# Will this change to a Trainium2 kernel pass its check?

The kernel runs 4 model parts in a row (aimv2, gmlpb, mamba370, rnnt) on the 8 cores of one Trainium2 chip. It is written with Tile and Bass and kept as a source tree under src/, which a build step joins into one file. The check builds it, runs it in the instruction-level simulator with the race detector on, and compares the outputs with a reference. The source before the change passes.

## The change

~~~diff
--- a/src/aimv2/dense.py
+++ b/src/aimv2/dense.py
@@ -60,7 +60,7 @@
         for _ in range(2):
             turned = turn.copy(nc.vector, k.dve)
         k.stream.issue("mwo01")
-        last = warm(k, k.bank[4], 8)
+        last = warm(k, k.bank[4], 18)
         finished(k, ["wposT", "bank0", "bank1"], turned, (k.pe, last))
         finished(k, "bank2", (k.act, done[2]), (k.pe, last))
 
--- a/src/aimv2/project.py
+++ b/src/aimv2/project.py
@@ -1,6 +1,7 @@
 from src.common.dims import ABC, ACT, ALU, D, F32
 from src.common.flips import flip, flip_out
 from src.common.norms import rstd
+from src.common.section import finished
 def project(k):
     nc, pe, dve = k.nc, k.pe, k.dve
     x0, x1 = k["x1_0"], k["x1_1"]
@@ -47,6 +48,7 @@
     act.hold(nc.vector, ready)
     c = dve(nc.vector.scalar_tensor_tensor(h1[:], x1[:], st[:, 5:6], k["gm_1"][:], ALU.mult, ALU.mult))
     dve.hold(nc.tensor, c)
+    finished(k, ["xo_0", "xo_1", "gm_0", "gm_1"], (dve, c))
     view, c = flip(k, k.bank[0], h1[:], 128, 4)
     pe.hold(nc.vector, c)
     for n in range(2):
--- a/src/common/exchange.py
+++ b/src/common/exchange.py
@@ -1,11 +1,9 @@
 def send(k, *moves):
     with k.tc.collective(replica_groups=[list(range(8))], shared_outs=[m[0] for m in moves], sems=len(moves)) as cc:
-        counts = []
         for sem, (out, src, pattern) in zip(cc.sems, moves):
             pattern, *sizes = pattern.split(";")
             how = "rearrange" if "S" in pattern.split("->")[0] else "repeat"
             sizes = {name: int(n) for name, n in (s.split("=") for s in sizes)}
-            counts.append(cc.remote_dma_broadcast_einops(out, src, remote_sem=sem, sizes=sizes or None, **{how: pattern}))
-        for sem, count, (out, _, _) in zip(cc.sems, counts, moves):
+            count = cc.remote_dma_broadcast_einops(out, src, remote_sem=sem, sizes=sizes or None, **{how: pattern})
             cc.wait_inc(sem, count, acquire=[out])
 
--- a/src/common/kit.py
+++ b/src/common/kit.py
@@ -17,10 +17,11 @@
         self.arena = Arena(tc.nc)
         self.bank = Banks(self)
         self.plan = {n: p for plan in plans for n, p in plan.items()}
-        self.kept, self.used, self.loose = {}, None, set()
+        self.kept, self.used = {}, None
         self.pe, self.act, self.dve, self.pool = self.engine_lanes = [Lane(tc, n) for n in ("pe", "act", "dve", "pool")]
         self.io = [Lane(tc, f"io{i}") for i in range(11)]
         self.lanes = [*self.engine_lanes, *self.io]
+        self.loose = set(self.io)
     def place(self, name, offset, shape, dtype=BF16):
         t = self.kept[name] = self.arena.place(name, offset, shape, dtype)
         if self.used is not None:
--- a/src/common/outputs.py
+++ b/src/common/outputs.py
@@ -1,25 +1,29 @@
 from src.common import exchange
 from src.common.dims import A, AB, ABC, BF16, CORES, D, SEQ
+def on_first(k):
+    return k.tc.If(k.nc.sync.partition_id() == 0)
 def gather(k, *sources):
     out = [k.nc.dram_tensor(name, [CORES, *t.shape], BF16) for name, t in sources]
     exchange.send(k, *[(g[:], t, "R p f -> S R p f") for g, (_, t) in zip(out, sources)])
     return out
 def store(k, out, g, rows):
     start = k.nc.sync.dma_start
-    start(out=out[0:480, :].rearrange("(i c j) f -> c i (j f)", c=CORES, j=SEQ), in_=g[:, 0:A, :].rearrange("c (i j) f -> c i (j f)", j=SEQ))
-    if rows >= AB:
+    with on_first(k):
+        start(out=out[0:480, :].rearrange("(i c j) f -> c i (j f)", c=CORES, j=SEQ), in_=g[:, 0:A, :].rearrange("c (i j) f -> c i (j f)", j=SEQ))
         start(out=out[480:512, :].rearrange("(c r) f -> c r f", c=8), in_=g[:, A:AB, :])
-    if rows >= ABC:
-        start(out=out[512:768, :].rearrange("(c r) f -> c r f", c=8), in_=g[:, AB:ABC, :])
+        if rows == ABC:
+            start(out=out[512:768, :].rearrange("(c r) f -> c r f", c=8), in_=g[:, AB:ABC, :])
 def gather_halves(k, y3):
     out = [k.nc.dram_tensor(f"y3_{h}", [CORES, 32, 512], BF16) for h in range(2)]
     exchange.send(k, *[(g[:], y3[:, h, :], "R (j t) f -> S R t (j f);j=4") for h, g in enumerate(out)])
     return out
 def store_halves(k, out, halves):
-    for h, g in enumerate(halves):
-        rows = out[240 * h:240 * h + 240, :].rearrange("(i c j) f -> c i (j f)", c=CORES, j=SEQ)
-        k.nc.sync.dma_start(out=rows, in_=g[:, 0:30, :].rearrange("c (i j) f -> c i (j f)", j=SEQ))
+    with on_first(k):
+        for h, g in enumerate(halves):
+            rows = out[240 * h:240 * h + 240, :].rearrange("(i c j) f -> c i (j f)", c=CORES, j=SEQ)
+            k.nc.sync.dma_start(out=rows, in_=g[:, 0:30, :].rearrange("c (i j) f -> c i (j f)", j=SEQ))
 def store_last(k, out, g):
-    for n in range(2):
-        k.nc.sync.dma_start(out=out[768:1280, 512 * n:512 * n + 512].rearrange("(c r) f -> c r f", c=8), in_=g[:, D * n:D * n + D, :])
+    with on_first(k):
+        for n in range(2):
+            k.nc.sync.dma_start(out=out[768:1280, 512 * n:512 * n + 512].rearrange("(c r) f -> c r f", c=8), in_=g[:, D * n:D * n + D, :])
 
--- a/src/gmlpb/dense_out.py
+++ b/src/gmlpb/dense_out.py
@@ -21,7 +21,8 @@
         pe.hold(nc.vector, c)
         c = dve(nc.vector.tensor_tensor(y[:], k.bank[5][0:ABC, :], k["y0_0"][:, 0:512], ALU.add))
         finished(k, "y1", (dve, c))
+        warm(k, k.bank[4], 8)
         finished(k, "send4", (dve, norm_in(k, c, k.bank[6])))
-        warm(k, k.bank[4], 8)
+        warm(k, k.bank[4], 18)
         tap_diagonals(k)
 
--- a/src/gmlpb/spatial.py
+++ b/src/gmlpb/spatial.py
@@ -21,5 +21,5 @@
         finished(k, "send3", copied[2], copied[3])
         for b in range(4):
             finished(k, f"bank{b}", (pe, pe.n), copied[b])
-        warm(k, k.bank[4], 8)
+        warm(k, k.bank[4], 12)
 
--- a/src/mamba370/link.py
+++ b/src/mamba370/link.py
@@ -32,9 +32,11 @@
     for a in (0, 2, 1, 3):
         bank, at = places[a]
         pe.hold(nc.vector, counts[3] if a == 1 else counts[a])
-        if a < 3:
-            lo, n = BEHIND[a]
-            dve(nc.vector.tensor_copy(k["gto"][:, lo:lo + n], bank[:, at + 128:at + 128 + n]))
         last = dve(nc.vector.tensor_tensor(k["gtd"][:, a, :], bank[:, at:at + 128], k["causal"][:], ALU.mult))
-    return last
+    dve.hold(nc.scalar, last)
+    for a in range(3):
+        bank, at = places[a]
+        lo, n = BEHIND[a]
+        copied = act(nc.scalar.copy(k["gto"][:, lo:lo + n], bank[:, at + 128:at + 128 + n]))
+    return last, copied
 
--- a/src/mamba370/mix.py
+++ b/src/mamba370/mix.py
@@ -2,9 +2,9 @@
 from src.common.lanes import Ring
 from src.mamba370.config import BEHIND, HEAD
 class Mix:
-    def __init__(self, k, banks, acc):
-        self.k, self.ring, self.acc = k, Ring(banks), acc
-        self.scaled, self.read, self.exp, self.freed, self.out = {}, {}, {}, 0, {}
+    def __init__(self, k, banks, columns):
+        self.k, self.ring, self.columns = k, Ring(banks), columns
+        self.scaled, self.read, self.exp, self.joined = {}, {}, {}, {}
     def spread(self, h, ready):
         k, nc = self.k, self.k.nc
         bank = self.ring.take(nc.tensor)
@@ -12,45 +12,49 @@
         c = k.pe(nc.tensor.matmul(bank[:], k["identf"][0:4, h:h + 1].to_broadcast([4, 128]), k["run"][:], start=True, stop=True))
         self.scaled[h] = (bank, c)
     def fade(self, h):
-        k, nc, rc = self.k, self.k.nc, self.k["runc"]
+        k, nc, rc, i = self.k, self.k.nc, self.k["runc"], h % 2
         bank, c = self.scaled[h]
         k.pe.hold(nc.vector, c)
+        k.dve.hold(nc.vector, self.columns)
+        k.dve.hold(nc.scalar, self.columns)
         if h:
             k.act.hold(nc.vector, self.exp[h - 1][0])
         for a in range(4):
             last = nc.vector.tensor_scalar(k["dg"][:, a, :], bank[:, 128 * a:128 * a + 128], rc[:, a, h:h + 1], 0.0, ALU.add, ALU.min)
         n = k.dve(last)
         k.pe.hold(nc.scalar, c)
-        k.dve.hold(nc.scalar, n)
-        diag = k.act(nc.scalar.activation(k["fdd"][:], k["dg"][:], ACT.Exp))
+        k.dve.hold(nc.scalar, max(n, self.joined.get(h - 2, 0)))
+        diag = k.act(nc.scalar.activation(k[f"fdd{i}"][:], k["dg"][:], ACT.Exp))
         for a, (lo, cols) in enumerate(BEHIND):
-            last = nc.scalar.activation(k["fdo"][:, lo:lo + cols], bank[:, 128 * a + 128:512], ACT.Exp, bias=rc[:, a, h:h + 1])
+            last = nc.scalar.activation(k[f"fdo{i}"][:, lo:lo + cols], bank[:, 128 * a + 128:512], ACT.Exp, bias=rc[:, a, h:h + 1])
         self.exp[h] = (diag, k.act(last))
         self.ring.give((k.act, self.exp[h][1]))
-        i = h % 2
-        k.act.hold(nc.vector, diag)
+    def join(self, h):
+        k, nc, i = self.k, self.k.nc, h % 2
+        k.act.hold(nc.vector, self.exp[h][1])
         if h > 1:
             k.pe.hold(nc.vector, self.read[h - 2])
-        k.dve(nc.vector.tensor_tensor(k[f"ltd{i}"][:], k["fdd"][:], k["gtd"][:], ALU.mult))
-        k.act.hold(nc.vector, self.exp[h][1])
-        self.freed = k.dve(nc.vector.tensor_tensor(k[f"lto{i}"][:], k["fdo"][:], k["gto"][:], ALU.mult))
+        k.dve(nc.vector.tensor_tensor(k[f"ltd{i}"][:], k[f"fdd{i}"][:], k["gtd"][:], ALU.mult))
+        self.joined[h] = k.dve(nc.vector.tensor_tensor(k[f"lto{i}"][:], k[f"fdo{i}"][:], k["gto"][:], ALU.mult))
     def product(self, h, ready):
         k, nc, i = self.k, self.k.nc, h % 2
         out = self.acc[h // 2][HEAD * i:HEAD * i + HEAD, :]
-        k.dve.hold(nc.tensor, max(self.freed, ready))
+        k.dve.hold(nc.tensor, max(self.joined[h], ready))
         for a in range(4):
             last = nc.tensor.matmul(out[:, 128 * a:128 * a + 128], k["vd"][:, a, h, :], k[f"ltd{i}"][:, a, :], start=a == 0, stop=False, skip_group_check=True)
             if a < 3:
                 lo, cols = BEHIND[a]
                 last = nc.tensor.matmul(out[:, 128 * a + 128:512], k["vd"][:, a, h, :], k[f"lto{i}"][:, lo:lo + cols], start=False, stop=a == 2, skip_group_check=True)
         self.read[h] = k.pe(last)
-    def finish(self, f):
+    def finish(self, f, engine, lane):
         k, nc, mix, send, zs = self.k, self.k.nc, self.k["mix"], self.k["send5"], self.k["zs"]
         k.pe.hold(nc.vector, self.read[2 * f + 1])
-        k.dve(nc.vector.scalar_tensor_tensor(mix[:], k["u"][:, f, :], k["skip"][:, f:f + 1], self.acc[f][:], ALU.mult, ALU.add))
-        k.dve.hold(nc.vector)
+        if f:
+            k.pool.hold(nc.vector)
+        c = k.dve(nc.vector.scalar_tensor_tensor(mix[:], k["u"][:, f, :], k["skip"][:, f:f + 1], self.acc[f][:], ALU.mult, ALU.add))
+        k.dve.hold(engine, c)
         view = lambda t: t.rearrange("p (i c j) -> p c i j", i=STEPS, c=CORES)
-        k.dve(nc.vector.tensor_tensor(send[:, :, f, 0:A].rearrange("p c (i j) -> p c i j", i=STEPS), view(mix[:, 0:480]), view(zs[:, f, 0:480]), ALU.mult))
+        lane(engine.tensor_tensor(send[:, :, f, 0:A].rearrange("p c (i j) -> p c i j", i=STEPS), view(mix[:, 0:480]), view(zs[:, f, 0:480]), ALU.mult))
         view = lambda t: t.rearrange("p (c j) -> p c j", c=CORES)
-        return k.dve(nc.vector.tensor_tensor(send[:, :, f, A:AB], view(mix[:, 480:512]), view(zs[:, f, 480:512]), ALU.mult))
+        return lane(engine.tensor_tensor(send[:, :, f, A:AB], view(mix[:, 480:512]), view(zs[:, f, 480:512]), ALU.mult))
 
--- a/src/mamba370/plan.py
+++ b/src/mamba370/plan.py
@@ -24,8 +24,10 @@
     "vd": (W + 52096, [128, 4, 4, 64], BF16),
     "gtd": (W + 54144, [128, 4, 128], BF16),
     "gto": (W + 55168, [128, 768], BF16),
-    "fdd": (W + 56704, [128, 4, 128], BF16),
-    "fdo": (W + 57728, [128, 768], BF16),
+    "fdd0": (W + 56704, [128, 4, 128], BF16),
+    "fdo0": (W + 57728, [128, 768], BF16),
+    "fdo1": (W + 16896, [128, 768], BF16),
+    "fdd1": (W + 18432, [128, 4, 128], BF16),
     "dg": (W + 59264, [128, 4, 128], F32),
     **{f"ltd{i}": (W + 61312 + 1024 * i, [128, 4, 128], BF16) for i in range(2)},
     **{f"lto{i}": (W + (63360 if i == 0 else 8192), [128, 768], BF16) for i in range(2)},
--- a/src/mamba370/sequence.py
+++ b/src/mamba370/sequence.py
@@ -1,5 +1,4 @@
-from src.aimv2.down import down_first, down_rest
-from src.common.feed import Feed
+from src.common.feed import warm
 from src.common.section import finished, section
 from src.mamba370 import link
 from src.mamba370.mix import Mix
@@ -13,41 +12,45 @@
             lane.hold(nc.tensor, c)
         ran = steps(k, p, k.bank[0])
         k.pe.hold(nc.sync)
-        k.stream.issue("rwo")
+        k.stream.issue("mwo10")
         nc.scalar.preload_act_table_set(EXP)
         p.tile(2, nc.scalar, k.act)
         p.tile(3, nc.vector, k.dve)
         p.tile(0, nc.scalar, k.act)
         p.conv(2)
-        cols = link.columns(k, ran, k.bank[0])
         p.tile(1, nc.scalar, k.act)
         p.conv(3)
-        mix = Mix(k, k.bank[5:7], None)
+        mix = Mix(k, k.bank[5:7], link.columns(k, ran, k.bank[0]))
         mix.spread(0, ran)
+        mix.fade(0)
         p.conv(0)
+        got, copied = link.links(k, p.u[3], [k.bank[1], k.bank[2], k.bank[0]])
         p.conv(1)
-        got = link.links(k, p.u[3], [k.bank[1], k.bank[2], k.bank[0]])
+        mix.spread(1, ran)
+        mix.fade(1)
         vd = link.values(k, p.u[1], k.bank[7])
+        mix.join(0)
         mix.acc = k.bank[3:5]
+        k.dve.hold(nc.tensor, got)
+        k.act.hold(nc.tensor, copied)
+        p.gate(0, k.bank[1])
         k.dve.hold(nc.tensor, p.u[1])
-        mix.fade(0)
-        mix.spread(1, ran)
-        k.dve.hold(nc.tensor, got)
-        p.gate(0, k.bank[1])
+        mix.product(0, vd)
+        mix.spread(2, ran)
+        mix.join(1)
         p.gate(1, k.bank[2])
         k.stream.release("wf", k.pe, k.pe.n)
-        feed = Feed(down_first(k, 1, k.bank[7], 2), down_rest(k, k.bank[0]))
-        k.dve.hold(nc.tensor)
-        feed.take(3)
-        for h in range(4):
-            mix.product(h, vd)
-            feed.take(4)
-            if h < 3:
-                mix.fade(h + 1)
-                if h < 2:
-                    mix.spread(h + 2, ran)
-            if h % 2:
-                end = mix.finish(h // 2)
-        finished(k, "send5", (k.dve, end))
-        feed.drain()
+        mix.fade(2)
+        mix.product(1, vd)
+        mix.spread(3, ran)
+        first = mix.finish(0, nc.gpsimd, k.pool)
+        mix.join(2)
+        mix.fade(3)
+        mix.product(2, vd)
+        mix.join(3)
+        mix.product(3, vd)
+        end = mix.finish(1, nc.vector, k.dve)
+        finished(k, "send5", (k.dve, end), (k.pool, first))
+        k.stream.issue("mwo11")
+        warm(k, k.bank[0], 14)
 
--- a/src/rnnt/last.py
+++ b/src/rnnt/last.py
@@ -1,4 +1,5 @@
-from src.common.dims import SIGMOID, LN_EXP
+from src.aimv2.down import down_first, down_rest
+from src.common.dims import LN_EXP, SIGMOID
 from src.common.feed import Feed
 from src.common.section import finished, section
 from src.mamba370 import own
@@ -10,7 +11,6 @@
     nc = k.nc
     with section(k, "last"):
         rows = biases(k, k.io[2])
-        k.stream.issue("rdn1")
         padded = k.pool(nc.gpsimd.memset(k["trC"][:], 0.0))
         nc.scalar.preload_act_table_set(LN_EXP)
         gained, squared = own.gains_out(k)
@@ -20,13 +20,17 @@
         nc.scalar.preload_act_table_set(SIGMOID)
         first.drain()
         ready = k.dve.n
+        k.stream.issue("mwo11")
         k.io[2].hold(nc.tensor, rows)
         ready = drive(k, ready)
         k.io[2].hold(nc.vector, rows)
         k.pool.hold(nc.vector, padded)
-        rest = Feed(own.w_out(k, 1, gained, lambda: None, k.bank[1]))
+        k.stream.issue("rup0")
+        k.stream.issue("rdn0")
+        rest = Feed(own.w_out(k, 1, gained, lambda: None, k.bank[1]), down_first(k, 1, k.bank[7], 2), down_rest(k, k.bank[0]))
         end = loop(k, ready, rest)
         rest.drain()
+        k.stream.issue("rdn1")
         nc.scalar.preload_act_table_set(LN_EXP)
         end = mlp(k, end)
         finished(k, "y3", (k.dve, end))
--- a/src/rnnt/loop.py
+++ b/src/rnnt/loop.py
@@ -41,7 +41,7 @@
             act(nc.scalar.activation((rg if bank is a else zg)[:], bank[:, 128:256] if bank is a else bank[:, 0:128], ACT.Sigmoid))
         if i + 1 < STEPS:
             drive_part(k, i + 1)
-        feed.take()
+        feed.take(3)
         act.hold(nc.vector, act.n - 1)
         dve(nc.vector.tensor_tensor(rn[:], rg[:], a[:, 0:128], ALU.mult))
         dve.hold(nc.vector)
--- a/src/rnnt/plan.py
+++ b/src/rnnt/plan.py
@@ -3,22 +3,22 @@
 from src.rnnt.config import DIM, GATES
 PLAN = {
     "rrow": (W + 16896, [1, GATES], BF16),
-    "rxT": (W, [128, 4, A], BF16),
-    "drive": (W + 512, [A, 3, DIM], BF16),
-    "trT": (W + 3584, [128, STEPS + 1, 128], BF16),
-    "state0": (W + 28672, [128, 128], F32),
-    "state1": (W + 29184, [128, 128], F32),
-    "hb": (W + 29696, [128, 128], BF16),
-    **{n: (W + 29952 + 512 * i, [128, 128], F32) for i, n in enumerate(("rg", "zg", "ng", "rn", "rn2", "zh", "omz", "nt"))},
-    "trC": (W + 34048, [128, 4, 64], BF16),
+    "rxT": (W + 41760, [128, 4, A], BF16),
+    "drive": (W + 42272, [A, 3, DIM], BF16),
+    "trT": (W + 45344, [128, STEPS + 1, 128], BF16),
+    "state0": (W + 48160, [128, 128], F32),
+    "state1": (W + 48672, [128, 128], F32),
+    "hb": (W + 49184, [128, 128], BF16),
+    **{n: (W + 49440 + 512 * i, [128, 128], F32) for i, n in enumerate(("rg", "zg", "ng", "rn", "rn2", "zh", "omz", "nt"))},
+    "trC": (W + 53536, [128, 4, 64], BF16),
     "bo": (W + 19968, [128, 128], BF16),
     "bmd": (W + 20224, [128, 128], BF16),
-    "x3": (W + 34560, [128, 2, 128], F32),
-    "rhn": (W + 35584, [128, 2, 128], BF16),
-    "rhT": (W + 36096, [128, 4, 64], BF16),
-    "rtmp": (W + 36608, [128, 4, 64], F32),
-    "rhid": (W + 37632, [128, 16, 64], BF16),
-    "y3": (W + 39680, [128, 2, 128], BF16),
-    "rstats": (W + 40192, [128, 24], F32),
+    "x3": (W + 54048, [128, 2, 128], F32),
+    "rhn": (W + 55072, [128, 2, 128], BF16),
+    "rhT": (W + 55584, [128, 4, 64], BF16),
+    "rtmp": (W + 56096, [128, 4, 64], F32),
+    "rhid": (W + 57120, [128, 16, 64], BF16),
+    "y3": (W + 59168, [128, 2, 128], BF16),
+    "rstats": (W + 59680, [128, 24], F32),
 }
 
--- a/src/schedule.py
+++ b/src/schedule.py
@@ -12,7 +12,7 @@
 from src.rnnt.last import last
 from src.rnnt import loads as rnnt_loads
 LOADS = [*gmlpb_loads.POSITION, *aimv2_loads.FIRST, *mamba_loads.W_IN, *aimv2_loads.DOWN[0], *gmlpb_loads.W_IN, *gmlpb_loads.W_OUT,
-         *aimv2_loads.DOWN[1], *mamba_loads.W_OUT[0], *rnnt_loads.GATES, *rnnt_loads.DENSE[:2], *mamba_loads.W_OUT[1], *rnnt_loads.DENSE[2:]]
+         *aimv2_loads.DOWN[1], *mamba_loads.W_OUT[0], *rnnt_loads.GATES, *mamba_loads.W_OUT[1], *rnnt_loads.DENSE]
 SLOT = [*range(14), 0,
         1, 2, 3,
         4, 5, 6,
@@ -20,7 +20,8 @@
         12, 13, 0,
         1, 2,
         7, 8, 9, 10,
-        11, 3, 4, 5, 6, 12, 13]
+        11, 3,
+        7, 8, 1, 2, 11]
 def run(k):
     outs = k.outs
     consts.build(k)
@@ -35,14 +36,15 @@
     exchange.send(k, (k["recv3"][:], k["send3"][:], "R f S q t -> S f R q t"))
     dense_out(k)
     exchange.send(k, (k["recv4"][:], k["send4"][:], "R p q l -> S p R q l"))
+    y1, = outputs.gather(k, ("y1_all", k["y1"][:]))
     sequence(k)
     exchange.send(k, (k["recv5"][:], k["send5"][:], "R p S f l -> S p R f l"))
     last(k)
-    first, rest, y1 = outputs.gather(k, ("y0_first", k["y0_0"][:]), ("y0_rest", k["y0_1"][:]), ("y1_all", k["y1"][:]))
-    outputs.store(k, outs[0], first, ABC)
-    outputs.store_last(k, outs[0], rest)
     outputs.store(k, outs[1], y1, ABC)
     y2, = outputs.gather(k, ("y2_all", k["y2"][:]))
     outputs.store(k, outs[2], y2, AB)
+    first, rest = outputs.gather(k, ("y0_first", k["y0_0"][:]), ("y0_rest", k["y0_1"][:]))
+    outputs.store(k, outs[0], first, ABC)
+    outputs.store_last(k, outs[0], rest)
     outputs.store_halves(k, outs[3], outputs.gather_halves(k, k["y3"]))
 
~~~

## Review

The change moves loads, exchanges, tiles and waits. This look asks which files the source tree holds, so that the code that places memory and issues loads can be opened.

~~~text
$ wc -l src/*
    1 src/NAME
   67 src/aimv2/attend.py
   80 src/aimv2/attention.py
   12 src/aimv2/config.py
   65 src/aimv2/dense.py
   32 src/aimv2/down.py
   42 src/aimv2/gate_up.py
   31 src/aimv2/loads.py
   62 src/aimv2/norm.py
   46 src/aimv2/plan.py
   54 src/aimv2/project.py
   38 src/aimv2/qkv.py
   37 src/aimv2/scores.py
  206 src/build.py
   19 src/common/arena.py
   33 src/common/consts.py
   10 src/common/dims.py
   10 src/common/exchange.py
   23 src/common/feed.py
   15 src/common/flips.py
   34 src/common/kit.py
   31 src/common/lanes.py
   17 src/common/norms.py
   24 src/common/outputs.py
   20 src/common/section.py
   44 src/common/stream.py
   45 src/common/vectors.py
    2 src/gmlpb/config.py
   76 src/gmlpb/dense_in.py
   26 src/gmlpb/dense_out.py
   34 src/gmlpb/loads.py
   23 src/gmlpb/plan.py
   30 src/gmlpb/position.py
   24 src/gmlpb/spatial.py
   26 src/main.py
    3 src/mamba370/config.py
   39 src/mamba370/link.py
   13 src/mamba370/loads.py
   55 src/mamba370/mix.py
   45 src/mamba370/own.py
   38 src/mamba370/plan.py
   66 src/mamba370/project.py
   52 src/mamba370/sequence.py
   23 src/mamba370/weights.py
    2 src/rnnt/config.py
   23 src/rnnt/drive.py
   32 src/rnnt/last.py
   24 src/rnnt/loads.py
   62 src/rnnt/loop.py
   97 src/rnnt/mlp.py
   23 src/rnnt/plan.py
   47 src/schedule.py
 1983 total
~~~

The tree lists 51 source files, with src/common/stream.py at 44 lines and src/schedule.py at 47. The next question is how src/schedule.py pairs LOADS with SLOT and in what order the sections and exchanges run before the change.

~~~text
$ cat -n src/schedule.py | sed -n '1,47p'
1	from src.aimv2 import loads as aimv2_loads
2	from src.aimv2.attention import attention
3	from src.aimv2.dense import dense
4	from src.common import consts, exchange, outputs, vectors
5	from src.common.dims import AB, ABC
6	from src.common.section import section
7	from src.gmlpb import loads as gmlpb_loads
8	from src.gmlpb.dense_out import dense_out
9	from src.gmlpb.spatial import spatial
10	from src.mamba370 import loads as mamba_loads
11	from src.mamba370.sequence import sequence
12	from src.rnnt.last import last
13	from src.rnnt import loads as rnnt_loads
14	LOADS = [*gmlpb_loads.POSITION, *aimv2_loads.FIRST, *mamba_loads.W_IN, *aimv2_loads.DOWN[0], *gmlpb_loads.W_IN, *gmlpb_loads.W_OUT,
15	         *aimv2_loads.DOWN[1], *mamba_loads.W_OUT[0], *rnnt_loads.GATES, *rnnt_loads.DENSE[:2], *mamba_loads.W_OUT[1], *rnnt_loads.DENSE[2:]]
16	SLOT = [*range(14), 0,
17	        1, 2, 3,
18	        4, 5, 6,
19	        7, 8, 9, 10, 11,
20	        12, 13, 0,
21	        1, 2,
22	        7, 8, 9, 10,
23	        11, 3, 4, 5, 6, 12, 13]
24	def run(k):
25	    outs = k.outs
26	    consts.build(k)
27	    attention(k)
28	    turn = "R e S t -> S e R t"
29	    exchange.send(k, (k["recv1a"][:], k["send1a"][:], turn), (k["recv1b"][:], k["send1b"][:], turn))
30	    with section(k, "vectors"):
31	        vectors.turn(k, k.bank[4:6])
32	    dense(k)
33	    exchange.send(k, (k["recv2"][:], k["gvn"][:].rearrange("p (s f) -> p s f", s=8), "R t S f -> S t R f"))
34	    spatial(k)
35	    exchange.send(k, (k["recv3"][:], k["send3"][:], "R f S q t -> S f R q t"))
36	    dense_out(k)
37	    exchange.send(k, (k["recv4"][:], k["send4"][:], "R p q l -> S p R q l"))
38	    sequence(k)
39	    exchange.send(k, (k["recv5"][:], k["send5"][:], "R p S f l -> S p R f l"))
40	    last(k)
41	    first, rest, y1 = outputs.gather(k, ("y0_first", k["y0_0"][:]), ("y0_rest", k["y0_1"][:]), ("y1_all", k["y1"][:]))
42	    outputs.store(k, outs[0], first, ABC)
43	    outputs.store_last(k, outs[0], rest)
44	    outputs.store(k, outs[1], y1, ABC)
45	    y2, = outputs.gather(k, ("y2_all", k["y2"][:]))
46	    outputs.store(k, outs[2], y2, AB)
47	    outputs.store_halves(k, outs[3], outputs.gather_halves(k, k["y3"]))
~~~

The question here is how issue and release find a load, a slot and the wait that guards the overwrite of a slot.

~~~text
$ cat -n src/common/stream.py | sed -n '1,44p'
1	from src.common.arena import RING, SLOT, SLOTS
2	from src.common.lanes import Lane
3	from src.common.section import finished
4	class Stream:
5	    def __init__(self, k, loads, slots):
6	        self.k, self.loads, self.next = k, loads, 0
7	        self.lane = [Lane(k.tc, f"slot{s}") for s in range(SLOTS)]
8	        self.slot = {load[0]: s for load, s in zip(loads, slots, strict=True)}
9	        self.holder, self.freed = {}, set()
10	        self.credit, self.arrival = {}, {}
11	        k.lanes += self.lane
12	        k.loose |= set(self.lane)
13	    def restart(self):
14	        self.credit, self.arrival = {}, {}
15	    def take(self, engine):
16	        name, shape, _ = self.loads[self.next]
17	        s = self.slot[name]
18	        old = self.holder.get(s)
19	        assert old is None or old in self.freed, f"{name} would overwrite {old}, which is still in use"
20	        for lane, count in self.credit.pop(s, ()):
21	            lane.hold(engine, count)
22	        self.holder[s] = name
23	        self.next += 1
24	        return self.k.place(name, RING + SLOT * s, shape)
25	    def issue(self, upto):
26	        k = self.k
27	        while upto not in self.holder.values() or self.holder[self.slot[upto]] != upto:
28	            name, _, parts = self.loads[self.next]
29	            t, lane = self.take(k.nc.sync), self.lane[self.slot[name]]
30	            for where, src in parts(k):
31	                lane.dma(k.nc.sync.dma_start(out=t[where], in_=src))
32	            self.arrival[name] = lane.n
33	            finished(k, name, (lane, lane.n))
34	    def ready(self, engine, *names):
35	        for name in names:
36	            if name in self.arrival:
37	                self.lane[self.slot[name]].hold(engine, self.arrival[name])
38	    def release(self, name, lane, count, last=True):
39	        s = self.slot[name]
40	        arrived = [(self.lane[s], self.arrival[name])] if name in self.arrival else []
41	        finished(self.k, name, *arrived, (lane, count))
42	        if last:
43	            self.credit[s] = ((lane, count),)
44	            self.freed.add(name)
~~~

The change replaces holds on lanes in src/mamba370/mix.py and leans on Ring. The question here is what hold, the lane call and Ring give and take do in src/common/lanes.py.

~~~text
$ cat -n src/common/lanes.py | sed -n '1,31p'
1	class Lane:
2	    def __init__(self, tc, name):
3	        self.sem, self.n, self.seen = tc.alloc_semaphore(name), 0, {}
4	    def restart(self):
5	        self.n, self.seen = 0, {}
6	    def __call__(self, inst, by=1):
7	        inst.then_inc(self.sem, by)
8	        self.n += by
9	        return self.n
10	    def dma(self, inst):
11	        return self(inst, 16)
12	    def hold(self, engine, count=None):
13	        count = self.n if count is None else count
14	        if count > self.seen.get(engine.engine, 0):
15	            engine.wait_ge(self.sem, count)
16	            self.seen[engine.engine] = count
17	class Ring:
18	    def __init__(self, items):
19	        self.items, self.turn = list(items), -1
20	        self.credit = [None] * len(self.items)
21	    def restart(self):
22	        self.credit = [None] * len(self.items)
23	    def take(self, *engines):
24	        self.turn += 1
25	        credit = self.credit[self.turn % len(self.items)]
26	        for lane, count in credit or ():
27	            for engine in engines:
28	                lane.hold(engine, count)
29	        return self.items[self.turn % len(self.items)]
30	    def give(self, *credit, back=0):
31	        self.credit[(self.turn - back) % len(self.items)] = credit
~~~

Stream.take asserts that the old holder of a slot is in freed and pops its credit only within one section. The question is which load names and parts src/rnnt/loads.py lists for GATES and DENSE.

~~~text
$ cat -n src/rnnt/loads.py | sed -n '1,24p'
1	ALL = slice(None)
2	def _gates(name, h, order):
3	    def parts(k):
4	        src = k.ins[name][256 * h:256 * h + 256, :].rearrange("(k p) (g n) -> p k g n", p=128, g=3)
5	        out = []
6	        for kt in range(2):
7	            for to, fro, n in order:
8	                out.append(((ALL, kt, slice(to, to + n)), src[:, kt, fro:fro + n]))
9	        return out
10	    return parts
11	def _plain(name, lo, n, k0, k1):
12	    return lambda k: [(ALL, k.ins[name][k0:k1, lo:lo + n].rearrange("(k p) n -> p k n", p=128))]
13	GATES = [(f"rin{h}", [128, 2, 3, 512], _gates("rnnt_w_in", h, [(0, 0, 3)])) for h in range(2)]
14	GATES += [(f"rback{h}", [128, 2, 3, 512], _gates("rnnt_w_back", h, [(0, 2, 1), (1, 0, 2)])) for h in range(2)]
15	DENSE = [("rwo", [128, 4, 512], _plain("rnnt_w_o", 0, 512, 0, 512))]
16	DENSE += [(f"rup{h}", [128, 4, 1024], _plain("rnnt_w_mup", 1024 * h, 1024, 0, 512)) for h in range(2)]
17	DENSE += [(f"rdn{h}", [128, 8, 512], _plain("rnnt_w_mdown", 0, 512, 1024 * h, 1024 * h + 1024)) for h in range(2)]
18	def biases(k, lane):
19	    start = k.nc.sync.dma_start
20	    lane.dma(start(out=k["rrow"][:], in_=k.ins["rnnt_b_in"].unsqueeze(0)))
21	    for t, name in (("bo", "rnnt_b_o"), ("bmd", "rnnt_b_mdown")):
22	        for j in range(4):
23	            lane.dma(start(out=k[t][32 * j:32 * j + 32, :], in_=k.ins[name][128 * j:128 * j + 128].partition_broadcast(32)))
24	    return lane.n
~~~

The change reorders the mamba section thoroughly. The question here is the order of engine work and of stream issues in src/mamba370/sequence.py before the change.

~~~text
$ cat -n src/mamba370/sequence.py | sed -n '1,52p'
1	from src.aimv2.down import down_first, down_rest
2	from src.common.feed import Feed
3	from src.common.section import finished, section
4	from src.mamba370 import link
5	from src.mamba370.mix import Mix
6	from src.mamba370.project import Project, in_order, steps
7	EXP = "exp_and_others"
8	def sequence(k):
9	    nc = k.nc
10	    with section(k, "mamba_sequence"):
11	        p = Project(k, k.bank[1:3], k.bank[3:5])
12	        for lane, c in in_order(k):
13	            lane.hold(nc.tensor, c)
14	        ran = steps(k, p, k.bank[0])
15	        k.pe.hold(nc.sync)
16	        k.stream.issue("rwo")
17	        nc.scalar.preload_act_table_set(EXP)
18	        p.tile(2, nc.scalar, k.act)
19	        p.tile(3, nc.vector, k.dve)
20	        p.tile(0, nc.scalar, k.act)
21	        p.conv(2)
22	        cols = link.columns(k, ran, k.bank[0])
23	        p.tile(1, nc.scalar, k.act)
24	        p.conv(3)
25	        mix = Mix(k, k.bank[5:7], None)
26	        mix.spread(0, ran)
27	        p.conv(0)
28	        p.conv(1)
29	        got = link.links(k, p.u[3], [k.bank[1], k.bank[2], k.bank[0]])
30	        vd = link.values(k, p.u[1], k.bank[7])
31	        mix.acc = k.bank[3:5]
32	        k.dve.hold(nc.tensor, p.u[1])
33	        mix.fade(0)
34	        mix.spread(1, ran)
35	        k.dve.hold(nc.tensor, got)
36	        p.gate(0, k.bank[1])
37	        p.gate(1, k.bank[2])
38	        k.stream.release("wf", k.pe, k.pe.n)
39	        feed = Feed(down_first(k, 1, k.bank[7], 2), down_rest(k, k.bank[0]))
40	        k.dve.hold(nc.tensor)
41	        feed.take(3)
42	        for h in range(4):
43	            mix.product(h, vd)
44	            feed.take(4)
45	            if h < 3:
46	                mix.fade(h + 1)
47	                if h < 2:
48	                    mix.spread(h + 2, ran)
49	            if h % 2:
50	                end = mix.finish(h // 2)
51	        finished(k, "send5", (k.dve, end))
52	        feed.drain()
~~~

The change calls columns behind conv(3) instead of ahead of it, and links ahead of conv(1). The question here is what Project does for tile, conv, gate and their waits.

~~~text
$ cat -n src/mamba370/project.py | sed -n '1,66p'
1	from src.common.dims import A, AB, ACT, ALU, CORES, STEPS
2	from src.common.lanes import Ring
3	from src.mamba370.config import DT, T, VAL, Z
4	def in_order(k):
5	    nc, recv, hT = k.nc, k["recv4"], k["mhT"]
6	    k.pool(nc.gpsimd.memset(k["pre"][:, :, 0:4], 0.0))
7	    ready = []
8	    for t, (engine, lane) in enumerate(((nc.vector, k.dve), (nc.scalar, k.act), (nc.vector, k.dve), (nc.gpsimd, k.pool))):
9	        copy = engine.copy if engine is nc.scalar else engine.tensor_copy
10	        ready.append((lane, lane(copy(hT[:, t, 0:480].rearrange("p (i c j) -> p i c j", i=STEPS, c=CORES), recv[:, :, t, 0:A].rearrange("p c (i j) -> p i c j", i=STEPS)))))
11	    ready.append((k.dve, k.dve(nc.vector.tensor_copy(hT[:, :, 480:512].rearrange("p k (c j) -> p k c j", c=CORES), recv[:, :, :, A:AB].rearrange("p c k j -> p k c j")))))
12	    return ready
13	class Project:
14	    def __init__(self, k, banks, conv_banks):
15	        self.k, self.ring, self.conv_ring, self.evac, self.turned = k, Ring(banks), Ring(conv_banks), {}, 0
16	        self.u, self.last = {}, {}
17	    def dense(self, bank, lo, m):
18	        k = self.k
19	        for kt in range(4):
20	            last = k.nc.tensor.matmul(bank[0:m, :], k["wf"][:, kt, lo:lo + m], k["mhT"][:, kt, :], start=kt == 0, stop=kt == 3)
21	        return k.pe(last)
22	    def tile(self, f, engine, lane):
23	        k, bank = self.k, self.ring.take(self.k.nc.tensor)
24	        c = self.dense(bank, VAL + 128 * f, 128)
25	        k.pe.hold(engine, c)
26	        copy = engine.copy if engine is k.nc.scalar else engine.tensor_copy
27	        n = lane(copy(k["pre"][:, f, 4:516], bank[:]))
28	        self.ring.give((lane, n))
29	        self.evac[f] = (lane, n)
30	    def conv(self, f):
31	        k, nc, bank = self.k, self.k.nc, self.conv_ring.take(self.k.nc.tensor)
32	        lane, n = self.evac[f]
33	        lane.hold(nc.tensor, n)
34	        for j in range(4):
35	            last = nc.tensor.matmul(bank[:], k["dtap"][:, 4 * f + j, :], k["pre"][:, f, 1 + j:513 + j], start=j == 0, stop=j == 3)
36	        self.u[f] = self.silu(k["u"][:, f, :], bank, k.pe(last))
37	        self.conv_ring.give((k.dve, self.u[f]))
38	    def gate(self, f, bank):
39	        c = self.dense(bank, Z + 128 * f, 128)
40	        return self.silu(self.k["zs"][:, f, :], bank, c)
41	    def silu(self, out, bank, ready):
42	        k, th = self.k, self.k[f"th{self.turned % 2}"]
43	        k.pe.hold(k.nc.scalar, ready)
44	        k.dve.hold(k.nc.scalar, self.last.get(self.turned % 2, 0))
45	        c = k.act(k.nc.scalar.activation(th[:], bank[:], ACT.Tanh))
46	        k.act.hold(k.nc.vector, c)
47	        self.last[self.turned % 2] = n = k.dve(k.nc.vector.scalar_tensor_tensor(out, th[:], 1.0, bank[:], ALU.add, ALU.mult))
48	        self.turned += 1
49	        return n
50	def steps(k, project, bank):
51	    nc, act, dve, pe = k.nc, k.act, k.dve, k.pe
52	    hf, xb, ab, dt, run = (k[n] for n in ("hf", "xb", "ab", "dt", "run"))
53	    pe.hold(nc.vector, project.dense(bank, DT, 4))
54	    c = dve(nc.vector.tensor_scalar(xb[:], bank[0:4, :], hf[:, 0:1], None, ALU.add))
55	    dve.hold(nc.scalar, c)
56	    act(nc.scalar.activation(ab[:], xb[:], ACT.Abs))
57	    act.hold(nc.scalar)
58	    act(nc.scalar.activation(ab[:], ab[:], ACT.Exp, scale=-1.0))
59	    act.hold(nc.scalar)
60	    c = act(nc.scalar.activation(ab[:], ab[:], ACT.Ln, bias=1.0))
61	    act.hold(nc.vector, c)
62	    dve(nc.vector.scalar_tensor_tensor(dt[:], xb[:], 0.0, ab[:], ALU.max, ALU.add))
63	    dve.hold(nc.vector)
64	    dve(nc.vector.tensor_scalar(xb[:], dt[:], hf[:, 1:2], -1.0, ALU.mult, ALU.mult))
65	    dve.hold(nc.vector)
66	    return dve(nc.vector.tensor_tensor_scan(run[:], k["ones"][0:4, 0:1].to_broadcast([4, T]), xb[:], 0.0, ALU.mult, ALU.add))
~~~

The change alters link.links, the place where columns is called and the readers of gto. The question here is what src/mamba370/link.py does before the change and what its waits cover.

~~~text
$ cat -n src/mamba370/link.py | sed -n '1,39p'
1	from src.common.dims import ALU, BF16
2	from src.mamba370.config import BEHIND, T
3	def columns(k, ready, bank):
4	    nc, pe, dve = k.nc, k.pe, k.dve
5	    dve.hold(nc.tensor, ready)
6	    for r in range(4):
7	        for i, src in enumerate(("run", "dt")):
8	            last = nc.tensor.transpose(bank[:, 16 * i + 4 * r:16 * i + 4 * r + 4], k[src][:, 128 * r:128 * r + 128], k["identf"][0:4, 0:4])
9	    pe.hold(nc.vector, pe(last))
10	    dve(nc.vector.tensor_scalar(k["runc"][:], bank[:, 0:16].rearrange("p (r h) -> p r h", r=4), -1.0, None, ALU.mult))
11	    return dve(nc.vector.tensor_copy(k["dtc"][:], bank[:, 16:32].rearrange("p (r h) -> p r h", r=4)))
12	def values(k, ready, bank):
13	    nc, pe, dve = k.nc, k.pe, k.dve
14	    dve.hold(nc.tensor, ready)
15	    ps = bank[:].bitcast(BF16)
16	    for r in range(4):
17	        for f in range(2):
18	            last = nc.tensor.transpose(ps[:, 256 * r + 128 * f:256 * r + 128 * f + 128], k["u"][:, f, 128 * r:128 * r + 128], k["ident"][:])
19	    pe.hold(nc.vector, pe(last))
20	    dve.hold(nc.vector)
21	    dt = k["dtc"][:].rearrange("p r h -> p (r h)").unsqueeze(2).to_broadcast([128, 16, 64])
22	    return dve(nc.vector.tensor_tensor(k["vd"][:].rearrange("p r h e -> p (r h) e"), ps.rearrange("p (g e) -> p g e", e=64), dt, ALU.mult))
23	def links(k, ready, banks):
24	    nc, pe, dve, act = k.nc, k.pe, k.dve, k.act
25	    dve.hold(nc.tensor, ready)
26	    places = ((banks[0], 0), (banks[1], 0), (banks[2], 0), (banks[1], 384))
27	    counts = {}
28	    for a in (0, 2, 1, 3):
29	        bank, at = places[a]
30	        t0 = 128 * a
31	        counts[a] = pe(nc.tensor.matmul(bank[:, at:at + T - t0], k["u"][:, 2, t0:t0 + 128], k["u"][:, 3, t0:T], start=True, stop=True))
32	    for a in (0, 2, 1, 3):
33	        bank, at = places[a]
34	        pe.hold(nc.vector, counts[3] if a == 1 else counts[a])
35	        if a < 3:
36	            lo, n = BEHIND[a]
37	            dve(nc.vector.tensor_copy(k["gto"][:, lo:lo + n], bank[:, at + 128:at + 128 + n]))
38	        last = dve(nc.vector.tensor_tensor(k["gtd"][:, a, :], bank[:, at:at + 128], k["causal"][:], ALU.mult))
39	    return last
~~~

The hazards lie in bank 0, which links rewrites holding only u[3] while columns now follows conv(3), in the reused slots, and in the gto and fd tiles. What does spread hold on the tensor engine?

~~~text
$ cat -n src/mamba370/mix.py | sed -n '1,55p'
1	from src.common.dims import A, AB, ACT, ALU, CORES, STEPS
2	from src.common.lanes import Ring
3	from src.mamba370.config import BEHIND, HEAD
4	class Mix:
5	    def __init__(self, k, banks, acc):
6	        self.k, self.ring, self.acc = k, Ring(banks), acc
7	        self.scaled, self.read, self.exp, self.freed, self.out = {}, {}, {}, 0, {}
8	    def spread(self, h, ready):
9	        k, nc = self.k, self.k.nc
10	        bank = self.ring.take(nc.tensor)
11	        k.dve.hold(nc.tensor, ready)
12	        c = k.pe(nc.tensor.matmul(bank[:], k["identf"][0:4, h:h + 1].to_broadcast([4, 128]), k["run"][:], start=True, stop=True))
13	        self.scaled[h] = (bank, c)
14	    def fade(self, h):
15	        k, nc, rc = self.k, self.k.nc, self.k["runc"]
16	        bank, c = self.scaled[h]
17	        k.pe.hold(nc.vector, c)
18	        if h:
19	            k.act.hold(nc.vector, self.exp[h - 1][0])
20	        for a in range(4):
21	            last = nc.vector.tensor_scalar(k["dg"][:, a, :], bank[:, 128 * a:128 * a + 128], rc[:, a, h:h + 1], 0.0, ALU.add, ALU.min)
22	        n = k.dve(last)
23	        k.pe.hold(nc.scalar, c)
24	        k.dve.hold(nc.scalar, n)
25	        diag = k.act(nc.scalar.activation(k["fdd"][:], k["dg"][:], ACT.Exp))
26	        for a, (lo, cols) in enumerate(BEHIND):
27	            last = nc.scalar.activation(k["fdo"][:, lo:lo + cols], bank[:, 128 * a + 128:512], ACT.Exp, bias=rc[:, a, h:h + 1])
28	        self.exp[h] = (diag, k.act(last))
29	        self.ring.give((k.act, self.exp[h][1]))
30	        i = h % 2
31	        k.act.hold(nc.vector, diag)
32	        if h > 1:
33	            k.pe.hold(nc.vector, self.read[h - 2])
34	        k.dve(nc.vector.tensor_tensor(k[f"ltd{i}"][:], k["fdd"][:], k["gtd"][:], ALU.mult))
35	        k.act.hold(nc.vector, self.exp[h][1])
36	        self.freed = k.dve(nc.vector.tensor_tensor(k[f"lto{i}"][:], k["fdo"][:], k["gto"][:], ALU.mult))
37	    def product(self, h, ready):
38	        k, nc, i = self.k, self.k.nc, h % 2
39	        out = self.acc[h // 2][HEAD * i:HEAD * i + HEAD, :]
40	        k.dve.hold(nc.tensor, max(self.freed, ready))
41	        for a in range(4):
42	            last = nc.tensor.matmul(out[:, 128 * a:128 * a + 128], k["vd"][:, a, h, :], k[f"ltd{i}"][:, a, :], start=a == 0, stop=False, skip_group_check=True)
43	            if a < 3:
44	                lo, cols = BEHIND[a]
45	                last = nc.tensor.matmul(out[:, 128 * a + 128:512], k["vd"][:, a, h, :], k[f"lto{i}"][:, lo:lo + cols], start=False, stop=a == 2, skip_group_check=True)
46	        self.read[h] = k.pe(last)
47	    def finish(self, f):
48	        k, nc, mix, send, zs = self.k, self.k.nc, self.k["mix"], self.k["send5"], self.k["zs"]
49	        k.pe.hold(nc.vector, self.read[2 * f + 1])
50	        k.dve(nc.vector.scalar_tensor_tensor(mix[:], k["u"][:, f, :], k["skip"][:, f:f + 1], self.acc[f][:], ALU.mult, ALU.add))
51	        k.dve.hold(nc.vector)
52	        view = lambda t: t.rearrange("p (i c j) -> p c i j", i=STEPS, c=CORES)
53	        k.dve(nc.vector.tensor_tensor(send[:, :, f, 0:A].rearrange("p c (i j) -> p c i j", i=STEPS), view(mix[:, 0:480]), view(zs[:, f, 0:480]), ALU.mult))
54	        view = lambda t: t.rearrange("p (c j) -> p c j", c=CORES)
55	        return k.dve(nc.vector.tensor_tensor(send[:, :, f, A:AB], view(mix[:, 480:512]), view(zs[:, f, 480:512]), ALU.mult))
~~~

Spread holds the tensor engine on the credit of its ring bank, of which there is none yet at spread(0), and on ready, which is ran; so spread(0) brings no wait on the columns reads. links then writes bank 0 holding u[3], set before columns runs. The question now is which file of the library holds the race detector.

~~~text
$ grep -rnE '[Rr]ace.?(detect|check)|vector.clock|happens.before|detect_race' lib/concourse
(library or docs, not printed)
~~~

The grep pointed to lib/concourse/race_detector.pyi line 2 and to timeline_sim.py lines 191 to 205, where one detector per core is described, but not how it decides. The question is whether race_detector.pyi says that order through semaphores, and PSUM as well as SBUF, decides a race.

~~~text
$ cat -n lib/concourse/race_detector.pyi | sed -n '1,70p'
(library or docs, not printed)
~~~

The stub tracks clocks and completion proofs, and calls two engines on one PSUM bank and quadrant with nothing ordering them a race, reads included. The next question is whether the slots that mwo11, rwo, rup and rdn now take are free: which lists name the loads, and where are they issued and released?

~~~text
$ grep -rnE 'stream\.(release|issue)\(|^(POSITION|FIRST|DOWN|W_IN|W_OUT|ISSUE)\b|^(FIRST|DOWN|W_IN|W_OUT) \+=' src
src/aimv2/down.py:11:                k.stream.release(f"down{n}{j}", pe, c, last=False)
src/aimv2/down.py:28:                    k.stream.release(f"down{n}{j}", pe, c)
src/aimv2/project.py:20:        k.stream.release(f"wo{j}", pe, c)
src/aimv2/dense.py:11:ISSUE = {1: "down01", 2: "win1", 3: "win0", 5: "wout1", 6: "down11", 7: "down12"}
src/aimv2/dense.py:18:        k.stream.issue("wpg")
src/aimv2/dense.py:28:                k.stream.issue(ISSUE[g])
src/aimv2/dense.py:62:        k.stream.issue("mwo01")
src/aimv2/attention.py:50:        k.stream.issue("up4")
src/aimv2/attention.py:64:        k.stream.issue("wzv")
src/aimv2/loads.py:11:FIRST = [(f"wo{j}", [128, 4, 1024], _cols("aimv2_w_o", 0, 1024, 512 * j, 512 * j + 512)) for j in range(2)]
src/aimv2/loads.py:14:FIRST += [("gu5", [128, 2, 8, 256], _two(2560, 256))]
src/aimv2/loads.py:15:DOWN = [[(f"down{n}{j}", [128, 8, 512], _down(n, j, cnt)) for j, cnt in enumerate((8, 8, 6))] for n in range(2)]
src/aimv2/gate_up.py:29:                        k.stream.release(name, pe, c)
src/common/vectors.py:5:FIRST = {"gmlpb_g_a0": 0, "gmlpb_b_a0": 4, "mamba370_g_a": 8, "mamba370_g_o": 16, "taps": 32, "rnnt_g_m": 48, "rnnt_b_m": 52, "rnnt_b_mup": 56}
src/gmlpb/dense_in.py:69:        k.stream.release(f"win{j}", pe, pe.n)
src/gmlpb/dense_out.py:20:            k.stream.release(f"wout{h}", pe, c)
src/gmlpb/loads.py:17:POSITION = [(f"wp{h}", [ABC, 4, T], _w_pos(h)) for h in range(2)]
src/gmlpb/loads.py:18:W_IN = [(f"win{j}", [128, 4, 1024], _w_in(j)) for j in (1, 2, 0)]
src/gmlpb/loads.py:19:W_OUT = [(f"wout{h}", [ABC, 8, DIM], _w_out(h)) for h in range(2)]
src/gmlpb/position.py:12:            k.stream.release(name, k.pool, c)
src/mamba370/sequence.py:16:        k.stream.issue("rwo")
src/mamba370/sequence.py:38:        k.stream.release("wf", k.pe, k.pe.n)
src/mamba370/own.py:39:                k.stream.release(f"mwo{n}{h}", pe, c)
src/mamba370/weights.py:18:    k.stream.release(name, dve, dve(last), last=part > 0)
src/mamba370/loads.py:12:W_IN = [("wzv", [128, 2, 8, 256], _zv), ("wpg", [128, 8, 260], _pg), ("wf", [128, 4, 772], None)]
src/mamba370/loads.py:13:W_OUT = [[(f"mwo{n}{h}", [128, 8, 512], _out(n, h)) for h in range(2)] for n in range(2)]
src/rnnt/drive.py:22:        k.stream.release(f"rin{h}", pe, c)
src/rnnt/last.py:13:        k.stream.issue("rdn1")
src/rnnt/loop.py:61:        k.stream.release(f"rback{h}", pe, pe.n)
src/rnnt/mlp.py:90:        k.stream.release(name, pe, c)
~~~

The grep with LOADS and SLOT gives mwo11 slot 3 of wf, rwo and rup0 slots 7 and 8 of rin0 and rin1, rup1 and rdn0 slots 1 and 2 of mwo00 and mwo01, rdn1 slot 11 of mwo10; each is released in the lists above. Against that stands bank 0 in the mamba section, where links holds only u[3] and columns now reads later. Does the check report this access pair as a data race?

## Verdict

1. Bank 0, the heaviest risk. columns (link.py 5-11) reads bank 0 on the vector engine. links writes it for a=2 from the tensor engine (lines 26-31), columns 0 to 255, over the 32 columns read. Its hold is u[3] (line 25).
2. Before, columns ran ahead of conv(3), so u[3] lay behind both reads. Now columns is an argument of Mix after conv(3), so its counts exceed u[3].
3. Between them the tensor engine holds ran in spread (mix.py 11), and the conv_ring credit u[2] and evac[0] in conv (project.py 31-33). None covers the reads; it likely fires.
4. Bank 2: links now precedes conv(1), but u[3] follows the tanh behind tile(1)'s copy. Closed.
5. gto: conv(1)'s silu makes the vector engine wait past copied before join(0). Closed.
6. fdd and fdo: fade waits for joined[h-2]. Closed.
7. Slots: new holders follow released loads (schedule.py, stream.py 19). Closed.
8. Open: on_first stores, io lanes, banks in drive and mlp, warm in dense and spatial.

Forecast: data race.

## The check

~~~text
tile_stack_aimv2_gmlpb_mamba370_rnnt.py: 50 modules, 1851 lines
E   concourse.bass_interp.WorkerRaceCondition: Worker process crashed during simulation: 1 (exit code 1), 2 (exit code 1), 3 (exit code 1), 4 (exit code 1), 5 (exit code 1), 6 (exit code 1), 7 (exit code 1), 8 (exit code 1)
E   Worker 1 raised bass_rust.PsumBankConflict: PSUM bank conflict (core 0): PE WRITE(bank0) and the earlier DVE READ(bank0) both use PSUM bank 0, partitions 0-31, and nothing orders them: the earlier instruction is DVE instruction #207 and engine PE is only synchronized with DVE instructions through #205. Two engines may not access one 2048-byte PSUM bank within the same 32-partition quadrant at the same time, reads included and whether or not their bytes overlap (here partitions 0-127 on DVE and 0-127 on PE): the bank is one single-ported RAM per partition and the hardware does not arbitrate. On trn2 the NEFF runs to completion and NRT reports TRAINIUM_NC_ERROR_TYPE_PSUM_COLLISION (NRT_EXEC_COMPLETED_WITH_ERR, code 1004), a colliding read can return corrupted data and a colliding Activation or DVE write is mostly dropped; measured for every pairing of a PE write, an Activation read or write and a DVE read or write in one block, clean across quadrants and across banks. Order the two with a semaphore wait, or put them on different banks. (neuron-cc's scheduler fences such pairs, in a
E   Prior Instruction I-2414 : DVE TensorCopy out=[dt.float32@timed_kernel/dtc_2413_set:[[16, 128], [1, 16]]] in=[dt.float32@bank0_set+16:[[512, 128], [1, 16]]]  update:S[dve]++1 layer=timed_kernel
E   Current Instruction I-2444 :  PE Matmult out=[dt.float32@bank0_set:[[512, 128], [1, 256]]] in=[dt.bfloat16@timed_kernel/u_2380_set+1792:[[2048, 128], [1, 256]], dt.bfloat16@timed_kernel/u_2380_set+1280:[[2048, 128], [1, 128]]] start_tensor_calc=True stop_tensor_calc=True tile_size=(128, 128) tile_position=(0, 0)  update:S[pe]++1 layer=timed_kernel
E   Prior READ AP: PhysicalAccessPattern(ap=[[512, 128], [1, 16]], offset=16, dtype=dt.float32, dynamic_ap_info=None, memref='bank0', memsetref='bank0_set', shape_register=None, bass_ap=None)
E   Current WRITE AP: PhysicalAccessPattern(ap=[[512, 128], [1, 256]], offset=0, dtype=dt.float32, dynamic_ap_info=None, memref='bank0', memsetref='bank0_set', shape_register=None, bass_ap=None)
E   Prior Instruction Traceback:
E     File "test_sim_stack_aimv2_gmlpb_mamba370_rnnt.py", line 1161, in test_tile_stack_aimv2_gmlpb_mamba370_rnnt
E       _rtest()
E     File "test_sim_stack_aimv2_gmlpb_mamba370_rnnt.py", line 867, in test_tile_stack_aimv2_gmlpb_mamba370_rnnt
E       _ret = tile_stack_aimv2_gmlpb_mamba370_rnnt_kernel(tc, ins, outs)
E     File "src/main.py:26, in tile_stack_aimv2_gmlpb_mamba370_rnnt_kernel
E       schedule__run(k)
E     File "src/schedule.py:40, in schedule__run
E       mamba370_sequence__sequence(k)
E     File "src/mamba370/sequence.py:23, in mamba370_sequence__sequence
E       mix = mamba370_mix__Mix(k, k.bank[5:7], mamba370_link__columns(k, ran, k.bank[0]))
E     File "src/mamba370/link.py:11, in mamba370_link__columns
E       return dve(nc.vector.tensor_copy(k["dtc"][:], bank[:, 16:32].rearrange("p (r h) -> p r h", r=4)))
E   Current Instruction Traceback:
E     File "test_sim_stack_aimv2_gmlpb_mamba370_rnnt.py", line 1161, in test_tile_stack_aimv2_gmlpb_mamba370_rnnt
E       _rtest()
E     File "test_sim_stack_aimv2_gmlpb_mamba370_rnnt.py", line 867, in test_tile_stack_aimv2_gmlpb_mamba370_rnnt
E       _ret = tile_stack_aimv2_gmlpb_mamba370_rnnt_kernel(tc, ins, outs)
E     File "src/main.py:26, in tile_stack_aimv2_gmlpb_mamba370_rnnt_kernel
E       schedule__run(k)
E     File "src/schedule.py:40, in schedule__run
E       mamba370_sequence__sequence(k)
E     File "src/mamba370/sequence.py:27, in mamba370_sequence__sequence
E       got, copied = mamba370_link__links(k, p.u[3], [k.bank[1], k.bank[2], k.bank[0]])
E     File "src/mamba370/link.py:31, in mamba370_link__links
E       counts[a] = pe(nc.tensor.matmul(bank[:, at:at + mamba370_config__T - t0], k["u"][:, 2, t0:t0 + 128], k["u"][:, 3, t0:mamba370_config__T], start=True, stop=True))
E   (The other workers' errors are in this exception's `raised`, and on stderr.)
1 failed
~~~

## Finding the cause

The check reports the bank 0 pair: DVE instruction 207, the dtc copy of link.py line 11, and the matmul of line 31, with PE synchronized through 205. The question is what lines 16 to 34 of the changed sequence.py read, and which hold stands ahead of links.

~~~text
$ cat -n src/mamba370/sequence.py | sed -n '8,56p'
8	    nc = k.nc
9	    with section(k, "mamba_sequence"):
10	        p = Project(k, k.bank[1:3], k.bank[3:5])
11	        for lane, c in in_order(k):
12	            lane.hold(nc.tensor, c)
13	        ran = steps(k, p, k.bank[0])
14	        k.pe.hold(nc.sync)
15	        k.stream.issue("mwo10")
16	        nc.scalar.preload_act_table_set(EXP)
17	        p.tile(2, nc.scalar, k.act)
18	        p.tile(3, nc.vector, k.dve)
19	        p.tile(0, nc.scalar, k.act)
20	        p.conv(2)
21	        p.tile(1, nc.scalar, k.act)
22	        p.conv(3)
23	        mix = Mix(k, k.bank[5:7], link.columns(k, ran, k.bank[0]))
24	        mix.spread(0, ran)
25	        mix.fade(0)
26	        p.conv(0)
27	        got, copied = link.links(k, p.u[3], [k.bank[1], k.bank[2], k.bank[0]])
28	        p.conv(1)
29	        mix.spread(1, ran)
30	        mix.fade(1)
31	        vd = link.values(k, p.u[1], k.bank[7])
32	        mix.join(0)
33	        mix.acc = k.bank[3:5]
34	        k.dve.hold(nc.tensor, got)
35	        k.act.hold(nc.tensor, copied)
36	        p.gate(0, k.bank[1])
37	        k.dve.hold(nc.tensor, p.u[1])
38	        mix.product(0, vd)
39	        mix.spread(2, ran)
40	        mix.join(1)
41	        p.gate(1, k.bank[2])
42	        k.stream.release("wf", k.pe, k.pe.n)
43	        mix.fade(2)
44	        mix.product(1, vd)
45	        mix.spread(3, ran)
46	        first = mix.finish(0, nc.gpsimd, k.pool)
47	        mix.join(2)
48	        mix.fade(3)
49	        mix.product(2, vd)
50	        mix.join(3)
51	        mix.product(3, vd)
52	        end = mix.finish(1, nc.vector, k.dve)
53	        finished(k, "send5", (k.dve, end), (k.pool, first))
54	        k.stream.issue("mwo11")
55	        warm(k, k.bank[0], 14)
~~~

Line 23 of sequence.py makes the dtc read after conv(3) of line 22, and line 27 passes p.u[3], the older vector count, to links. Mix keeps the count of that read as columns. Does a hold on this count, in place of p.u[3], order bank 0 in the run?

The message names the dtc copy of link.py line 11, a vector read of bank 0 (instruction 207), and the links matmul of line 31, a tensor write of bank 0, with PE synchronized through instruction 205 alone. The two later vector instructions are the runc and dtc reads of lines 10 and 11. links holds the tensor engine on its ready argument (line 25), which sequence.py line 27 sets to p.u[3]. The change moved link.columns from ahead of conv(3) into the Mix argument at line 23, behind conv(3) at line 22, so u[3] no longer covers these reads. The count that columns returns lies above u[3] on the same lane, so it covers both u and the reads.

~~~diff
--- a/src/mamba370/sequence.py
+++ b/src/mamba370/sequence.py
@@ -24,7 +24,7 @@
         mix.spread(0, ran)
         mix.fade(0)
         p.conv(0)
-        got, copied = link.links(k, p.u[3], [k.bank[1], k.bank[2], k.bank[0]])
+        got, copied = link.links(k, mix.columns, [k.bank[1], k.bank[2], k.bank[0]])
         p.conv(1)
         mix.spread(1, ran)
         mix.fade(1)
~~~

The bank 0 conflict between the dtc read and the links matmul should go, as PE then waits for the vector count of that read. The kernel likely passes; the stores on one core, the io lanes and the banks of drive and mlp were not read, so another error from these stays possible.

~~~text
tile_stack_aimv2_gmlpb_mamba370_rnnt.py: 50 modules, 1851 lines
Relative error of output 0 in the simulator: 3.386e-03
Relative error of output 1 in the simulator: 5.303e-03
Relative error of output 2 in the simulator: 7.127e-03
Relative error of output 3 in the simulator: 8.397e-03
1 passed
~~~

## Why

In src/mamba370/sequence.py the change moved link.columns from ahead of conv(3) into the Mix argument behind it. The vector engine's runc and dtc reads of bank 0 (link.py lines 10 and 11) thus came after u[3], while links still held the tensor engine only on p.u[3] before its matmul wrote bank 0. The check raised PsumBankConflict: the dtc read was DVE instruction 207, and PE was synchronized with DVE through 205. Replacing p.u[3] by mix.columns in the links call was the one edit of the try, and the kernel then passed, which isolates this wait.

In the source before the change and in these runs, the bank 0 write in links passed where the dve count given as ready belonged to the dtc read or a later vector instruction, and failed where it belonged to an earlier one.

Read before the verdict: src/schedule.py:1-47, src/common/stream.py:1-44, src/common/lanes.py:1-31, src/rnnt/loads.py:1-24, src/mamba370/sequence.py:1-52, src/mamba370/project.py:1-66, src/mamba370/link.py:1-39, src/mamba370/mix.py:1-55, lib/concourse/race_detector.pyi:1-70.
